# Will this change to a Trainium2 kernel pass its check?

The kernel runs 3 model parts in a row (gte, moonl, ernie) on the 8 cores of one Trainium2 chip. It is written with Tile and Bass and kept as a source tree under src/, which a build step joins into one file. The check builds it, runs it in the instruction-level simulator with the race detector on, and compares the outputs with a reference. The source before the change passes.

## The change

~~~diff
--- a/src/common/exchange.py
+++ b/src/common/exchange.py
@@ -1,10 +1,12 @@
 from src.common.kit import CORES
 GROUPS = [list(range(CORES))]
-def exchange(kit, moves, lane="a"):
+def exchange(kit, moves, lane="a", behind=None):
     with kit.tc.collective(replica_groups=GROUPS, shared_outs=[m[1] for m in moves], sems=len(moves), stream=lane) as cc:
         incs = []
         for (kind, out, src, pattern, sizes), sem in zip(moves, cc.sems):
             incs.append(cc.remote_dma_broadcast_einops(out, src, remote_sem=sem, sizes=sizes, **{kind: pattern}))
+            if behind:
+                kit.late.append((cc.triggers[-1], behind))
         for (_, out, _, _, _), sem, inc in zip(moves, cc.sems, incs):
             cc.wait_inc(sem, inc, acquire=[out])
 def gather(out, src):
--- a/src/common/kit.py
+++ b/src/common/kit.py
@@ -10,7 +10,7 @@
 class Kit:
     def __init__(self, tc, ins, outs, arena):
         self.tc, self.nc, self.ins, self.outs, self.arena = tc, tc.nc, ins, outs, arena
-        self.turns = {}
+        self.turns, self.late = {}, []
         self.marks = {}
     def turn(self, name):
         self.turns[name] = self.turns.get(name, -1) + 1
--- a/src/gte/finish.py
+++ b/src/gte/finish.py
@@ -1,7 +1,6 @@
 from src.common.exchange import exchange, gather
 from src.common.ffn import add_shares
 from src.common.kit import Alu
-from src.common.order import wait_for
 from src.common.transpose import columns_to_rows
 from src.gte.config import SPAN, SPANS
 from src.gte.output import norm
@@ -13,9 +12,8 @@
         norm(kit, y, None, x, s, "gte_g_m", "gte_b_m")
 def send(kit):
     rows = kit.sb("gte_y_tok")
-    (copy,) = columns_to_rows(kit, rows[:], kit.sb("gte_y")[:], 3)
-    wait_for(kit, copy, kit.marks["moonl_queries"])
+    columns_to_rows(kit, rows[:], kit.sb("gte_y")[:], 3)
     every = kit.sb("gte_y_all")
-    exchange(kit, [gather(every[:], rows[:])], "out")
+    exchange(kit, [gather(every[:], rows[:])], "out", behind="moonl_queries")
     kit.nc.sync.dma_start(out=kit.outs[0][:, :].rearrange("(i r) d -> i r d", r=8), in_=every[:])
 
--- a/src/gte/load.py
+++ b/src/gte/load.py
@@ -37,21 +37,23 @@
         ps = kit.ps(6 + c, [P, 8, TOKENS], BF16)
         for s in range(8):
             nc.tensor.transpose(ps[:, s, :], rep[:, c, s, :], kit.mats["ident"][:TOKENS, :TOKENS])
-        copy(out[:, c, :], ps[:].rearrange("p s i -> p (s i)"))
-    nc.scalar.copy(kit.sb("gte_cs_own")[:], out[:, :, bass.ds(kit.half_act * QUERIES, QUERIES)])
+        copy(out[:, c, :].rearrange("p (i s) -> p i s", s=8), ps[:].rearrange("p s i -> p i s"))
+        nc.scalar.copy(kit.sb("gte_cs_own")[:, c, :].rearrange("p (s i) -> p s i", s=4), ps[:, bass.ds(kit.half_act * 4, 4), :])
 def bias_columns(kit):
     ps = kit.ps(7, [P, 4], BF16)
     kit.nc.tensor.transpose(ps[:], kit.sb("gte_bias_rows")[:], kit.mats["ident"][:4, :4])
     kit.nc.vector.tensor_copy(kit.sb("gte_bias")[:], ps[:])
 def columns(kit, tile):
-    nc, rows = kit.nc, kit.sb(f"gte_rows{tile}")
+    nc, rows, cols = kit.nc, kit.sb(f"gte_rows{tile}"), kit.sb("gte_cols")
     ps = kit.ps(tile % 2, [P, TILES, P], BF16)
     for k in range(TILES):
         nc.tensor.transpose(ps[:, k, :], rows[:].rearrange("t (p k) -> t k p", k=TILES)[:, k, :], kit.mats["ident"])
-    copy = nc.scalar.copy if tile % 2 else nc.vector.tensor_copy
-    out = kit.sb("gte_cols")[:].rearrange("p k (s i) -> p k s i", s=8)
-    for k in range(0, TILES, 3):
-        copy(out[:, k : k + 3, :, 16 * tile : 16 * tile + 16], ps[:, k : k + 3, :].rearrange("p k (i s) -> p k s i", s=8))
+    for k, copy in ((0, nc.vector.tensor_copy), (3, nc.scalar.copy)):
+        copy(cols[:, k : k + 3, tile * P : (tile + 1) * P], ps[:, k : k + 3, :])
+def half_columns(kit, tile):
+    src = kit.sb("gte_cols")[:, :, tile * P : (tile + 1) * P].rearrange("p k (i s) -> p k s i", s=8)
+    out = kit.sb("gte_cols_own")[:].rearrange("p k (s i) -> p k s i", s=4)[:, :, :, 16 * tile : 16 * tile + 16]
+    kit.nc.scalar.copy(out, src[:, :, bass.ds(kit.half_act * 4, 4), :])
 def own_columns(kit):
     nc, bias, w, x = kit.nc, kit.sb("gte_bias_v"), (kit.sb("gte_w_o"), kit.sb("gte_w_o_rest")), kit.sb("gte_x")
     ps = kit.ps(3, [P, 2, GROUPS], BF16)
--- a/src/gte/plan.py
+++ b/src/gte/plan.py
@@ -1,5 +1,5 @@
 from src.common.kit import BF16, F32, P
-from src.common.stages import G_ATT, G_END, G_FFN, G_OUT, G_QKV, LOAD, M_ATT, M_OUT
+from src.common.stages import G_ATT, G_END, G_FFN, G_OUT, G_QKV, LOAD, M_OUT, M_QKV
 from src.gte.config import ALL, COLS, GROUPS, HEADS, KEY_TILES, QUERIES, SPAN, SPANS, TILES, TOKENS, WIDTH
 def bufs(buf):
     weights = [buf(f"gte_w_{w}", (P, TILES, COLS), BF16, LOAD, G_ATT) for w in ("k", "q", "v")]
@@ -17,7 +17,7 @@
         ]
     return weights + spans + [
         *(buf(f"gte_rows{tile}", (P, WIDTH), BF16, LOAD, G_QKV) for tile in range(KEY_TILES)),
-        buf("gte_cols", (P, TILES, ALL), BF16, LOAD, G_ATT),
+        buf("gte_cols", (P, TILES, ALL), BF16, LOAD, G_QKV),
         buf("gte_x_tok", (TOKENS, WIDTH), BF16, LOAD, G_ATT),
         buf("gte_x", (P, TILES, TOKENS), BF16, G_ATT, G_OUT),
         buf("gte_cs_tok", (TOKENS, 2, 8, 32), BF16, LOAD, G_QKV),
@@ -30,8 +30,9 @@
         buf("gte_bias_v", (P, 2, GROUPS), BF16, G_ATT, G_ATT),
         buf("gte_x_plus", (P, TILES, TOKENS), F32, G_ATT, G_OUT),
         buf("gte_half", (P, 2), F32, LOAD, G_ATT),
-        buf("gte_raw0", (P, 1, QUERIES), BF16, G_QKV, G_QKV),
-        buf("gte_raw1", (P, 1, QUERIES), BF16, G_QKV, G_QKV),
+        *(buf(f"gte_raw_k{i}", (P, 2, P), BF16, G_QKV, G_QKV) for i in range(2)),
+        *(buf(f"gte_raw_q{i}", (P, 1, QUERIES), BF16, G_QKV, G_QKV) for i in range(2)),
+        buf("gte_cols_own", (P, TILES, QUERIES), BF16, G_QKV, G_QKV),
         buf("gte_k", (P, 2, ALL), BF16, G_QKV, G_ATT),
         buf("gte_v", (P, KEY_TILES, COLS), BF16, G_QKV, G_ATT),
         buf("gte_q", (P, HEADS, QUERIES), BF16, LOAD, G_ATT),
@@ -50,7 +51,7 @@
         buf("gte_x1", (P, TILES, TOKENS), F32, G_OUT, G_END),
         buf("gte_sum2", (P, TILES, TOKENS), F32, G_FFN, G_END),
         buf("gte_y", (P, TILES, TOKENS), BF16, G_END, M_OUT),
-        buf("gte_y_tok", (TOKENS, WIDTH), BF16, M_ATT, M_OUT),
-        buf("gte_y_all", (TOKENS, 8, WIDTH), BF16, M_ATT, M_OUT),
+        buf("gte_y_tok", (TOKENS, WIDTH), BF16, M_QKV, M_OUT),
+        buf("gte_y_all", (TOKENS, 8, WIDTH), BF16, M_QKV, M_OUT),
     ]
 
--- a/src/gte/qkv.py
+++ b/src/gte/qkv.py
@@ -1,43 +1,49 @@
-import concourse.bass as bass
 from concourse.mybir import EngineType
 from src.common.kit import Act, P
 from src.common.rope import turn
 from src.gte.config import COLS, HEADS, KEY_TILES, QUERIES, TILES, place
-from src.gte.load import angles, bias_columns, columns
-PIECES = (("k", 0, 0), ("k", 1, 0), ("k", 0, 1), ("k", 1, 1), ("q", 0, 0), ("q", 1, 0))
-def _project(kit, n):
-    (which, tile, half), nc, cols = PIECES[n], kit.nc, kit.sb("gte_cols")
-    w, ps, column = kit.sb(f"gte_w_{which}"), kit.ps(2 + n % 2, [P, 1, QUERIES]), 2 * (which == "k") + tile
-    own = bass.ds(kit.half_pe * QUERIES, QUERIES) if which == "q" else slice(half * QUERIES, (half + 1) * QUERIES)
+from src.gte.load import angles, bias_columns, columns, half_columns
+def _keys(kit, n):
+    nc, cols, w, raw = kit.nc, kit.sb("gte_cols"), kit.sb("gte_w_k"), kit.sb(f"gte_raw_k{n % 2}")
+    ps = kit.ps(2 + n % 2, [P, 2, P])
+    for tile in range(2):
+        for k in range(TILES):
+            nc.tensor.matmul(ps[:, tile, :], lhsT=w[:, k, 64 * tile : 64 * tile + P], rhs=cols[:, k, n * P : (n + 1) * P], start=k == 0, stop=k == TILES - 1)
+        nc.scalar.activation(raw[:, tile, :], ps[:, tile, :], Act.Identity, bias=kit.sb("gte_bias")[:, 2 + tile : 3 + tile])
+def _turn_keys(kit, n):
+    at = slice(n * P, (n + 1) * P)
+    turn(kit, kit.sb(f"gte_raw_k{n % 2}")[:], kit.mats["gte_swap"], kit.sb("gte_cs")[:, :, at], 4 + n % 2, (f"turn_one{n % 2}", f"turn_two{n % 2}"),
+         [(slice(0, P), kit.sb("gte_k")[:, :, at])])
+def _values(kit, n):
+    nc, cols, w = kit.nc, kit.sb("gte_cols"), kit.sb("gte_w_v")
+    ps = kit.ps(6 + n % 2, [P, COLS])
     for k in range(TILES):
-        nc.tensor.matmul(ps[:, 0, :], lhsT=w[:, k, 64 * tile : 64 * tile + P], rhs=cols[:, k, own], start=k == 0, stop=k == TILES - 1)
-    nc.scalar.activation(kit.sb(f"gte_raw{n % 2}")[:], ps[:], Act.Identity, bias=kit.sb("gte_bias")[:, column : column + 1])
-def _turn(kit, n):
-    which, tile, half = PIECES[n]
-    if which == "k":
-        writes = [(slice(0, P), kit.sb("gte_k")[:, tile : tile + 1, half * QUERIES : (half + 1) * QUERIES])]
-        cs = kit.sb("gte_cs")[:, :, half * QUERIES : (half + 1) * QUERIES]
-    else:
-        writes = [(place(h)[1], kit.sb("gte_q")[place(h)[1], h : h + 1, :]) for h in range(HEADS) if place(h)[0] == tile]
-        cs = kit.sb("gte_cs_own")
-    turn(kit, kit.sb(f"gte_raw{n % 2}")[:], kit.mats["gte_swap"], cs, 4 + n % 2, (f"turn_one{n % 2}", f"turn_two{n % 2}"), writes)
-def _values(kit, tile):
-    nc, cols, w = kit.nc, kit.sb("gte_cols"), kit.sb("gte_w_v")
-    ps = kit.ps(tile % 2, [P, COLS])
+        nc.tensor.matmul(ps[:], lhsT=cols[:, k, n * P : (n + 1) * P], rhs=w[:, k, :], start=k == 0, stop=k == TILES - 1)
+    nc.vector.tensor_copy(kit.sb("gte_v")[:, n, :], ps[:])
+def _queries(kit, tile):
+    nc, cols, w = kit.nc, kit.sb("gte_cols_own"), kit.sb("gte_w_q")
+    ps = kit.ps(2 + (KEY_TILES + tile) % 2, [P, 1, QUERIES])
     for k in range(TILES):
-        nc.tensor.matmul(ps[:], lhsT=cols[:, k, tile * P : (tile + 1) * P], rhs=w[:, k, :], start=k == 0, stop=k == TILES - 1)
-    nc.scalar.copy(kit.sb("gte_v")[:, tile, :], ps[:])
+        nc.tensor.matmul(ps[:, 0, :], lhsT=w[:, k, 64 * tile : 64 * tile + P], rhs=cols[:, k, :], start=k == 0, stop=k == TILES - 1)
+    nc.scalar.activation(kit.sb(f"gte_raw_q{tile}")[:], ps[:], Act.Identity, bias=kit.sb("gte_bias")[:, tile : tile + 1])
+def _turn_queries(kit, tile):
+    writes = [(place(h)[1], kit.sb("gte_q")[place(h)[1], h : h + 1, :]) for h in range(HEADS) if place(h)[0] == tile]
+    n = (KEY_TILES + tile) % 2
+    turn(kit, kit.sb(f"gte_raw_q{tile}")[:], kit.mats["gte_swap"], kit.sb("gte_cs_own"), 4 + n, (f"turn_one{n}", f"turn_two{n}"), writes)
 def qkv(kit):
     with kit.tc.manual_schedule(engines={EngineType.PE, EngineType.Activation, EngineType.DVE}):
         angles(kit)
-        for tile in range(KEY_TILES):
-            columns(kit, tile)
         bias_columns(kit)
-        _project(kit, 0)
-        for n in range(len(PIECES)):
-            if n + 1 < len(PIECES):
-                _project(kit, n + 1)
-            _turn(kit, n)
-            if n < KEY_TILES:
-                _values(kit, n)
+        for n in range(KEY_TILES):
+            columns(kit, n)
+            if n:
+                _turn_keys(kit, n - 1)
+            _keys(kit, n)
+            half_columns(kit, n)
+            _values(kit, n)
+        _queries(kit, 0)
+        _turn_keys(kit, KEY_TILES - 1)
+        _queries(kit, 1)
+        for tile in range(2):
+            _turn_queries(kit, tile)
 
--- a/src/schedule.py
+++ b/src/schedule.py
@@ -1,6 +1,7 @@
 from src.common.arena import Arena, Buf
 from src.common.consts import const_bufs, consts, set_consts, warm
 from src.common.kit import BF16, Kit
+from src.common.order import wait_for
 from src.common.scratch import scratch_bufs
 from src.common.stages import E_END
 from src.common.stream import Stream, weight
@@ -37,11 +38,11 @@
     kit = Kit(tc, ins, outs, Arena(tc, stack, bufs))
     kit.vec, kit.tables, kit.stream = vec, Tables(kit), Stream(kit)
     stage = Stages(kit)
-    kit.half_pe, kit.half_act = tc.nc.tensor.partition_id() // 4, tc.nc.scalar.partition_id() // 4
+    kit.half_act = tc.nc.scalar.partition_id() // 4
     kit.me = tc.nc.gpsimd.partition_id()
     kit.half = kit.me // 4
     (ident, swaps), (tiles, angles) = consts(kit), gte_load.tokens(kit)
-    stage.stream(None, ident, angles, tiles, gte_load.projection(kit, "k"), gte_load.biases(kit), swaps, gte_load.projection(kit, "q"), gte_load.projection(kit, "v"))
+    stage.stream(None, ident, angles, tiles[:1], gte_load.projection(kit, "k"), gte_load.biases(kit), tiles[1:2], gte_load.projection(kit, "v"), swaps, tiles[2:], gte_load.projection(kit, "q"))
     kit.me_sync = tc.nc.sync.partition_id()
     stage.fence()
     kit.tables.switch(EXP_LN)
@@ -67,12 +68,12 @@
     stage("moonl latents", moonl_qkv.normed, moonl_qkv.latents)
     stage.fence()
     stage("ernie keys", ernie_cache.transposes(2, 4), warm_up(6))
+    stage("gte send", gte_finish.send)
     stage.fence()
     stage("moonl heads", moonl_qkv.heads)
     stage.fence()
     stage("moonl attention", moonl_attention.attention)
     stage.fence()
-    stage("gte send", gte_finish.send)
     stage.stream("moonl_queries", *weights("ernie", "q"))
     stage("warm", warm_up(6))
     stage("moonl output", moonl_output.output)
@@ -93,6 +94,8 @@
     stage("ernie ffn", ernie_ffn.ffn, warm_up(6))
     stage.fence()
     stage("ernie finish", ernie_finish.finish)
+    for inst, mark in kit.late:
+        wait_for(kit, inst, kit.marks[mark])
 def weights(layer, *names):
     return [f"{layer}_w_{n}" for n in names]
 def warm_up(count):
~~~

## Review

This look opens src/schedule.py to see the order of stages, where fences lie, and where the moved stage "gte send" stands.

~~~text
$ cat -n src/schedule.py | sed -n '1,80p'
1	from src.common.arena import Arena, Buf
2	from src.common.consts import const_bufs, consts, set_consts, warm
3	from src.common.kit import BF16, Kit
4	from src.common.scratch import scratch_bufs
5	from src.common.stages import E_END
6	from src.common.stream import Stream, weight
7	from src.common.tables import EXP_LN, Tables
8	from src.common.vectors import Vectors
9	from src.ernie import attention as ernie_attention
10	from src.ernie import cache as ernie_cache
11	from src.ernie import ffn as ernie_ffn
12	from src.ernie import finish as ernie_finish
13	from src.ernie import load as ernie_load
14	from src.ernie import output as ernie_output
15	from src.ernie import plan as ernie_plan
16	from src.ernie import qkv as ernie_qkv
17	from src.gte import attention as gte_attention
18	from src.gte import ffn as gte_ffn
19	from src.gte import finish as gte_finish
20	from src.gte import load as gte_load
21	from src.gte import output as gte_output
22	from src.gte import plan as gte_plan
23	from src.gte import qkv as gte_qkv
24	from src.moonl import attention as moonl_attention
25	from src.moonl import ffn as moonl_ffn
26	from src.moonl import finish as moonl_finish
27	from src.moonl import load as moonl_load
28	from src.moonl import output as moonl_output
29	from src.moonl import plan as moonl_plan
30	from src.moonl import qkv as moonl_qkv
31	VECTORS = (("gte_g_a", 768), ("gte_b_a", 768), ("gte_g_m", 768), ("gte_b_m", 768), ("moonl_g_a", 1024), ("moonl_g_c", 256),
32	           ("moonl_g_m", 1024), ("ernie_g_a", 1024), ("ernie_g_m", 1024))
33	def run(tc, ins, outs, stack):
34	    vec = Vectors(VECTORS)
35	    bufs = const_bufs(Buf, E_END) + scratch_bufs(Buf) + vec.bufs(Buf, E_END)
36	    bufs += gte_plan.bufs(Buf) + moonl_plan.bufs(Buf) + ernie_plan.bufs(Buf)
37	    kit = Kit(tc, ins, outs, Arena(tc, stack, bufs))
38	    kit.vec, kit.tables, kit.stream = vec, Tables(kit), Stream(kit)
39	    stage = Stages(kit)
40	    kit.half_pe, kit.half_act = tc.nc.tensor.partition_id() // 4, tc.nc.scalar.partition_id() // 4
41	    kit.me = tc.nc.gpsimd.partition_id()
42	    kit.half = kit.me // 4
43	    (ident, swaps), (tiles, angles) = consts(kit), gte_load.tokens(kit)
44	    stage.stream(None, ident, angles, tiles, gte_load.projection(kit, "k"), gte_load.biases(kit), swaps, gte_load.projection(kit, "q"), gte_load.projection(kit, "v"))
45	    kit.me_sync = tc.nc.sync.partition_id()
46	    stage.fence()
47	    kit.tables.switch(EXP_LN)
48	    stage("gte prepare", set_consts, warm_up(8))
49	    stage.fence()
50	    stage("gte small", gte_load.clear, gte_load.load_own, moonl_load.clear, vec.load, moonl_load.load, ernie_load.load)
51	    stage.stream(None, gte_load.output_weight(kit), *weights("gte", "gate", "up", "down"), *weights("moonl", "kv", "lift", "q", "o", "gate", "up", "down"))
52	    stage("gte qkv", gte_qkv.qkv)
53	    stage("gte attention", gte_attention.attention)
54	    stage.fence()
55	    stage("prepare", turn_vectors, gte_load.own_columns)
56	    stage.fence()
57	    stage("gte output", gte_output.output)
58	    stage("prepare", moonl_load.turn_weight, moonl_load.prepare, ernie_load.prepare, warm_up(8))
59	    stage.fence()
60	    stage("gte ffn", gte_ffn.ffn)
61	    stage.stream("gte_ffn", "ernie_keys", *weights("ernie", "k", "v"))
62	    stage.fence()
63	    stage("ernie keys", ernie_cache.transposes(0, 2))
64	    stage.fence()
65	    stage("gte finish", gte_finish.finish)
66	    stage.stream("gte_finish1", "ernie_vals")
67	    stage("moonl latents", moonl_qkv.normed, moonl_qkv.latents)
68	    stage.fence()
69	    stage("ernie keys", ernie_cache.transposes(2, 4), warm_up(6))
70	    stage.fence()
71	    stage("moonl heads", moonl_qkv.heads)
72	    stage.fence()
73	    stage("moonl attention", moonl_attention.attention)
74	    stage.fence()
75	    stage("gte send", gte_finish.send)
76	    stage.stream("moonl_queries", *weights("ernie", "q"))
77	    stage("warm", warm_up(6))
78	    stage("moonl output", moonl_output.output)
79	    stage("ernie keys", ernie_cache.transposes(4, 6), warm_up(4))
80	    stage.fence()
~~~

The order is clear: before the change gte send followed moonl attention; now it precedes the fence before moonl heads. This look opens the rest of src/schedule.py: how are stages, streams and fences built?

~~~text
$ cat -n src/schedule.py | sed -n '80,150p'
80	    stage.fence()
81	    stage("moonl ffn", moonl_ffn.ffn)
82	    stage.stream("moonl_ffn", ernie_load.output_weight(kit, 0), ernie_load.output_weight(kit, 1))
83	    stage.fence()
84	    stage("moonl finish", moonl_finish.first)
85	    stage.stream("moonl_finish0", *weights("ernie", "gate", "up", "down"))
86	    stage("ernie qkv", ernie_qkv.normed, ernie_qkv.queries_and_keys, ernie_qkv.values)
87	    stage.fence()
88	    stage("ernie attention", ernie_attention.attention)
89	    stage("ernie output", ernie_output.output)
90	    stage.fence()
91	    stage("moonl send", moonl_finish.second, moonl_finish.send)
92	    stage.fence()
93	    stage("ernie ffn", ernie_ffn.ffn, warm_up(6))
94	    stage.fence()
95	    stage("ernie finish", ernie_finish.finish)
96	def weights(layer, *names):
97	    return [f"{layer}_w_{n}" for n in names]
98	def warm_up(count):
99	    return lambda kit: warm(kit, count, 7)
100	def turn_vectors(kit):
101	    kit.vec.turn(kit, 3)
102	class Stages:
103	    def __init__(self, kit):
104	        self.kit = kit
105	    def __call__(self, name, *parts):
106	        with self.kit.nc.named_scope(name.replace(" ", "_")):
107	            for part in parts:
108	                part(self.kit)
109	    def fence(self):
110	        self.kit.tc.no_sync_barrier()
111	    def stream(self, gate, *loads, queue=None):
112	        flat = []
113	        for load in loads:
114	            flat += load_of(self.kit, load) if isinstance(load, str) else load
115	        with self.kit.nc.named_scope(f"stream_{gate}"):
116	            return self.kit.stream.window(f"stream_{gate}", flat, self.kit.marks.get(gate), queue)
117	def load_of(kit, name):
118	    if name in ("ernie_keys", "ernie_vals"):
119	        return ernie_load.cache(kit, name, name.replace("keys", "k_past").replace("vals", "v_past"))
120	    return weight(kit, name)
~~~

Where do wait_for, the marks and the exchanges stand in src/?

~~~text
$ grep -rnE 'wait_for|marks|\.late|half_pe|half_act|triggers|exchange\(' src
src/gte/output.py:14:                kit.marks.setdefault("gte_output", mm)
src/gte/output.py:20:        exchange(kit, [gather(kit.sb(f"gte_x1_all{s}")[:], half[:])], "ab"[s])
src/gte/finish.py:4:from src.common.order import wait_for
src/gte/finish.py:17:    wait_for(kit, copy, kit.marks["moonl_queries"])
src/gte/finish.py:19:    exchange(kit, [gather(every[:], rows[:])], "out")
src/gte/attention.py:54:    exchange(kit, [scatter(kit.sb("gte_mix_recv")[:], kit.sb("gte_mix")[:])], "a")
src/gte/attention.py:56:    exchange(kit, [scatter(kit.sb("gte_mix_rest_recv")[:], kit.sb("gte_mix_rest")[:])], "b")
src/gte/ffn.py:14:        exchange(kit, [scatter(kit.sb(f"gte_recv{s}")[:], part[:])], "ab"[s])
src/gte/load.py:41:    nc.scalar.copy(kit.sb("gte_cs_own")[:], out[:, :, bass.ds(kit.half_act * QUERIES, QUERIES)])
src/gte/qkv.py:11:    own = bass.ds(kit.half_pe * QUERIES, QUERIES) if which == "q" else slice(half * QUERIES, (half + 1) * QUERIES)
src/ernie/output.py:12:    exchange(kit, [gather(kit.sb("ernie_x1_all")[:], x1[:])])
src/ernie/ffn.py:25:    exchange(kit, [gather(kit.sb("ernie_recv")[:], part[:])])
src/moonl/output.py:20:        exchange(kit, [gather(kit.sb(f"moonl_h2_all{s}")[:], h2[:])], "ab"[s])
src/moonl/finish.py:17:    exchange(kit, [gather(every[:], rows[:])], "out")
src/moonl/attention.py:42:    exchange(kit, [scatter(kit.sb("moonl_mix_recv")[:], out[:])])
src/moonl/ffn.py:14:        exchange(kit, [scatter(kit.sb(f"moonl_recv{s}")[:], part[:])], "ab"[s])
src/moonl/qkv.py:17:        exchange(kit, [gather(kit.sb(f"moonl_h_all{half}")[:], h[:, 4 * half : 4 * half + 4, :].rearrange("p t n -> p (t n)"))], lane)
src/moonl/qkv.py:33:    exchange(kit, [gather(kit.sb("moonl_lat_all")[:], lat[:]), gather(kit.sb("moonl_k_rot_all")[ROPED], k_rot)])
src/moonl/qkv.py:42:            kit.marks.setdefault("moonl_queries", mm)
src/schedule.py:40:    kit.half_pe, kit.half_act = tc.nc.tensor.partition_id() // 4, tc.nc.scalar.partition_id() // 4
src/schedule.py:67:    stage("moonl latents", moonl_qkv.normed, moonl_qkv.latents)
src/schedule.py:116:            return self.kit.stream.window(f"stream_{gate}", flat, self.kit.marks.get(gate), queue)
src/common/kit.py:14:        self.marks = {}
src/common/stream.py:2:from src.common.order import wait_for
src/common/stream.py:20:            wait_for(self.kit, section, gate)
src/common/order.py:8:def wait_for(kit, later, earlier):
src/common/ffn.py:12:                kit.marks.setdefault(f"{cfg.name}_ffn", mm)
src/common/ffn.py:28:        kit.marks.setdefault(name, mm)
src/common/exchange.py:3:def exchange(kit, moves, lane="a"):
~~~

The grep did not show what wait_for does; it is defined at src/common/order.py line 8. This look asks: what edge does wait_for add, and of which kind?

~~~text
$ cat -n src/common/order.py | sed -n '1,60p'
1	from concourse import mybir
2	_DATA = mybir.DependencyReason.DATA
3	SYNC = mybir.DependencyInfo(mybir.DependencyClass.Sync, _DATA)
4	NO_SYNC = mybir.DependencyInfo(mybir.DependencyClass.NoSync, _DATA)
5	def _inst(x):
6	    inner = getattr(x, "ins", None)
7	    return inner if hasattr(inner, "name") else x
8	def wait_for(kit, later, earlier):
9	    kit.tc.add_manual_dep(_inst(later), _inst(earlier).name, SYNC)
10	def issue_behind(kit, later, earlier):
11	    kit.tc.add_manual_dep(_inst(later), _inst(earlier).name, NO_SYNC)
~~~

wait_for adds a Sync data dependency from the later instruction on the earlier one. This look opens src/moonl/qkv.py: which instruction is the mark moonl_queries at line 42?

~~~text
$ cat -n src/moonl/qkv.py | sed -n '1,80p'
1	from concourse.mybir import EngineType
2	from src.common.exchange import exchange, gather
3	from src.common.kit import Act, Alu, P
4	from src.common.norm import inverse_rms, scale
5	from src.common.project import project
6	from src.common.rope import turn
7	from src.moonl.config import ALL, BLOCKS, DIMS, EPS, FIRST, LATENT, NOPE, OF_GTE, OWN, ROPE, ROPED, TILES, TOKENS, WIDTH, source
8	def normed(kit):
9	    x, h, rstd = kit.sb("gte_y"), kit.sb("moonl_h"), kit.sb("rstd0")[:, :TOKENS]
10	    squares = kit.sb("square0")[:, : OF_GTE * TOKENS].rearrange("p (t n) -> p t n", n=TOKENS)
11	    own = x[:, :, FIRST:]
12	    kit.nc.vector.tensor_tensor(out=squares, in0=own, in1=own, op=Alu.mult)
13	    inverse_rms(kit, rstd, squares, [source(t) for t in range(TILES)], WIDTH, EPS, 0)
14	    gain = kit.vec.col("moonl_g_a")
15	    scale(kit, h[:], own, gain, rstd, "ffn_act0")
16	    for half, lane in enumerate("bc"):
17	        exchange(kit, [gather(kit.sb(f"moonl_h_all{half}")[:], h[:, 4 * half : 4 * half + 4, :].rearrange("p t n -> p (t n)"))], lane)
18	def latents(kit):
19	    nc, w, h, lat, raw = kit.nc, kit.sb("moonl_w_kv"), kit.sb("moonl_h"), kit.sb("moonl_lat"), kit.sb("moonl_raw_k")
20	    ps, rot = kit.ps(1, [P, 2, TOKENS]), kit.ps(2, [P, 1, TOKENS])
21	    project(kit, ps, TILES, lambda k, m: w[:, k, m * P : (m + 1) * P], lambda k: h[:, k, :])
22	    for k in range(TILES):
23	        nc.tensor.matmul(rot[ROPED, 0, :], lhsT=w[:, k, LATENT:], rhs=h[:, k, :], start=k == 0, stop=k == TILES - 1)
24	    squares = kit.sb("half0")[:, : 2 * TOKENS].rearrange("p (t n) -> p t n", n=TOKENS)
25	    nc.scalar.activation(squares, ps[:], Act.Square)
26	    rstd = kit.sb("mean")[:, :TOKENS]
27	    inverse_rms(kit, rstd, squares, range(2), LATENT, EPS, 0)
28	    gain = kit.vec.col("moonl_g_c")
29	    scale(kit, lat[:].rearrange("p (t n) -> p t n", n=TOKENS), ps[:], gain, rstd, "ffn_act1")
30	    nc.scalar.copy(raw[ROPED], rot[ROPED])
31	    k_rot = kit.sb("moonl_k_rot")[ROPED]
32	    turn(kit, raw[ROPED], kit.mats["moonl_swap"], kit.sb("moonl_cs"), 3, ("turn_one0", "turn_two0"), [(ROPED, k_rot.unsqueeze(1))], ROPED)
33	    exchange(kit, [gather(kit.sb("moonl_lat_all")[:], lat[:]), gather(kit.sb("moonl_k_rot_all")[ROPED], k_rot)])
34	def queries(kit):
35	    nc, w, every, q, raw = kit.nc, kit.sb("moonl_w_q_turned"), [kit.sb(f"moonl_h_all{i}") for i in range(2)], kit.sb("moonl_q"), kit.sb("moonl_raw_q")
36	    banks = [kit.ps(4 + part, [P, ALL]) for part in range(2)]
37	    for part, (low, high) in enumerate(((0, P), (P, OWN * DIMS))):
38	        for k in range(TILES):
39	            h = every[k // 4][:, :, k % 4 * TOKENS : (k % 4 + 1) * TOKENS].rearrange("p r (j i) -> p j r i", j=BLOCKS)
40	            out = banks[part][: high - low, :].rearrange("p (j r i) -> p j r i", j=BLOCKS, r=8)
41	            mm = nc.tensor.matmul(out, lhsT=w[:, k, low:high], rhs=h, start=k == 0, stop=k == TILES - 1)
42	            kit.marks.setdefault("moonl_queries", mm)
43	        if part == 0:
44	            nc.scalar.copy(raw[NOPE:], banks[0][NOPE:].unsqueeze(1))
45	            lift_keys(kit)
46	            rows = slice(NOPE, P)
47	            writes = [(slice(NOPE + ROPE * n, NOPE + ROPE * (n + 1)), q[ROPED, n : n + 1, :]) for n in range(OWN)]
48	            turn(kit, raw[rows], kit.mats["moonl_swap"], kit.sb("moonl_cs_all"), 6, ("turn_one0", "turn_two0"), writes, rows)
49	    for part in range(2):
50	        nc.scalar.copy(q[:NOPE, part, :], banks[part][:NOPE])
51	def lift_keys(kit):
52	    nc, w, lat, keys = kit.nc, kit.sb("moonl_w_lift"), kit.sb("moonl_lat_tiles"), kit.sb("moonl_k")
53	    every, rot = kit.sb("moonl_lat_all"), kit.sb("moonl_k_rot_all")
54	    for k in range(2):
55	        src = by_block(every[:, :, k * TOKENS : (k + 1) * TOKENS])
56	        nc.vector.tensor_copy(lat[:, k].rearrange("p j (r i) -> p j r i", r=8), src)
57	    for h in range(OWN):
58	        ps = kit.ps(h, [NOPE, ALL])
59	        for k in range(2):
60	            nc.tensor.matmul(ps[:], lhsT=w[:, k, h * P : h * P + NOPE], rhs=lat[:, k].rearrange("p j n -> p (j n)"), start=k == 0, stop=k == 1)
61	        nc.vector.tensor_copy(keys[:NOPE, h, :], ps[:])
62	        nc.gpsimd.tensor_copy(blocks(keys[ROPED, h, :]), by_block(rot[ROPED]))
63	def lift_values(kit):
64	    nc, w, lat = kit.nc, kit.sb("moonl_w_lift"), kit.sb("moonl_lat_tiles")
65	    ps = kit.ps(2, [P, BLOCKS, OWN, 64])
66	    for j in range(BLOCKS):
67	        for k in range(2):
68	            cols = w[:, k, :].rearrange("p (h c) -> p h c", h=OWN)[:, :, NOPE:]
69	            nc.tensor.matmul(ps[:, j], lhsT=lat[:, k, j, :], rhs=cols, start=j == 0 and k == 0, stop=k == 1, skip_group_check=True)
70	    nc.scalar.copy(kit.sb("moonl_v")[:], ps[:].rearrange("p j h c -> p j (h c)"))
71	def heads(kit):
72	    with kit.tc.manual_schedule(engines={EngineType.PE}):
73	        queries(kit)
74	        lift_values(kit)
75	def by_block(view):
76	    return view.rearrange("p r (j i) -> p j r i", j=BLOCKS)
77	def blocks(tile):
78	    return tile.rearrange("p (j r i) -> p j r i", j=BLOCKS, r=8)
~~~

The mark is the first query matmul, src/moonl/qkv.py line 41. Which files in the libraries define the collective context, its triggers list, add_manual_dep and no_sync_barrier?

~~~text
$ grep -rnE 'def collective|\.triggers|triggers:|def remote_dma_broadcast_einops|def wait_inc|def add_manual_dep|def no_sync_barrier|def manual_schedule' lib/concourse
(library or docs, not printed)
~~~

The library search pointed to lib/concourse/tile.py: triggers is a field at line 713, appended at lines 1007 and 1104. This look reads lines 945 to 1012: on which engine does the trigger sit?

~~~text
$ cat -n lib/concourse/tile.py | sed -n '945,1012p'
(library or docs, not printed)
~~~

The trigger is a gpsimd (Pool) instruction carrying an issue-order token. The mark now comes later in trace order and behind the fence. The question for lib/concourse/tile_rust.pyi around line 824 is what order no_sync_barrier sets between instructions before and after it, and on which engines.

~~~text
$ cat -n lib/concourse/tile_rust.pyi | sed -n '805,850p'
(library or docs, not printed)
~~~

The stub says that, within one basic block, the fence keeps earlier-traced code ahead of later code on every engine, without waits. It names two exceptions: inside the body of a tile_critical section the call has no effect, and where a strict barrier follows the fence, any loop, branch or block() traced behind that strict barrier is no longer held. The send is now before a fence and its mark behind it. What do the pages of docs say of no_sync_barrier and of add_manual_dep?

~~~text
$ grep -rnE 'no_sync_barrier|add_manual_dep|manual dep|traced later' docs
(library or docs, not printed)
~~~

What does the page on Tile in docs say of cycles of dependencies and of deadlock found at build?

~~~text
$ grep -rnE '[Cc]ycle of|dependency cycle|a cycle|deadlock|backward|later instruction' docs/trainium-docs/programming-models/02-tile.md
(library or docs, not printed)
~~~

The grep pointed to docs 02-tile.md line 206, on manual schedules: the build ends in a deadlock where, in the written order of an engine, an instruction lacks a pool slot whose sole release comes from an instruction written behind it on that engine. The changed column layout is decided by its readers. This look opens src/gte/attention.py: does the attention read gte_k, gte_v and gte_q in a key order that the change keeps consistent?

~~~text
$ cat -n src/gte/attention.py | sed -n '1,60p'
1	from concourse.mybir import EngineType
2	from src.common.exchange import exchange, scatter
3	from src.common.kit import Alu, P
4	from src.common.softmax import add_rows, diagonal, exponentials, inverse_sums, mix_values, negative_max
5	from src.gte.config import KEY_TILES, QUERIES, SCALE, place
6	UNITS = [[(h, q, 128, 0)] for h in range(2) for q in (0, 128)] + [[(0, 256, 64, 0), (1, 256, 64, 64)]]
7	UNITS += [[(2, 0, 128, 0)], [(2, 128, 128, 0)], [(2, 256, 64, 0)]]
8	def maxima(kit, u):
9	    nc, q, keys, low = kit.nc, kit.sb("gte_q"), kit.sb("gte_k"), kit.sb("gte_max")
10	    ps = kit.ps(2 * (kit.turn("maxima") % 2), [P, 2, 512], banks=2)
11	    rows = sum(n for _, _, n, _ in UNITS[u])
12	    for head, first, n, at in UNITS[u]:
13	        for half in range(2):
14	            nc.tensor.matmul(ps[at : at + n, half, :QUERIES], lhsT=q[:, head, first : first + n], rhs=keys[:, place(head)[0], half * QUERIES : (half + 1) * QUERIES], start=True, stop=True)
15	    negative_max(kit, low[:rows, u : u + 1], ps[:rows, :, :QUERIES])
16	    diagonal(kit, kit.sb("gte_diag")[:, u, :], low[:, u : u + 1], P)
17	def weights(kit, head, tile):
18	    nc, q, keys, diag = kit.nc, kit.sb("gte_q"), kit.sb("gte_k"), kit.sb("gte_diag")
19	    ps = kit.ps(4 + kit.turn("weights") % 2, [P, QUERIES])
20	    nc.tensor.matmul(ps[:], lhsT=keys[:, place(head)[0], tile * P : (tile + 1) * P], rhs=q[:, head, :], start=True, stop=False, skip_group_check=True)
21	    for u, parts in enumerate(UNITS):
22	        for h, first, n, at in parts:
23	            if h == head:
24	                add_rows(kit, ps[:, first : first + n], diag[:, u, at : at + n], P)
25	    exponentials(kit, kit.sb("gte_p")[:, head, tile, :], ps[:], SCALE)
26	def accumulate(kit, heads, acc, tile):
27	    v, p = kit.sb("gte_v"), kit.sb("gte_p")
28	    for i, head in enumerate(heads):
29	        mix_values(kit, acc, i, v[:, tile, head * 64 : head * 64 + 64], p[:, head, tile, :], tile == 0, tile == KEY_TILES - 1, one_bank=False)
30	def finish(kit, acc, out, inverse, rows):
31	    half = kit.sb("gte_half")
32	    inverse_sums(kit, inverse, acc[:rows, 1])
33	    for h in range(2):
34	        slots = out[:, 4 * h : 4 * h + 4, :].rearrange("p s i -> p (s i)")
35	        kit.nc.vector.scalar_tensor_tensor(out=slots, in0=acc[:rows, 0], scalar=half[:rows, h : h + 1], in1=inverse, op0=Alu.mult, op1=Alu.mult)
36	ORDER = "M4 M0 M1 W00 M2 W01 W02 M3 W03 W04 M5 W10 W11 M6 A0 W12 A1 M7 W13 A2 W14 A3 W20 A4 W21 W22 B0 W23 B1 W24 B2 B3 B4"
37	def attention(kit):
38	    acc = rest = None
39	    with kit.tc.manual_schedule(engines={EngineType.PE}):
40	        for step in ORDER.split():
41	            kind, at = step[0], [int(c) for c in step[1:]]
42	            if kind == "M":
43	                maxima(kit, *at)
44	            elif kind == "W":
45	                weights(kit, *at)
46	            elif kind == "A":
47	                acc = acc or kit.ps(6, [P, 2, 512], banks=2)
48	                accumulate(kit, (0, 1), acc[:, :, :QUERIES], *at)
49	            else:
50	                rest = rest or kit.ps(0, [P, 2, 512], banks=2)
51	                accumulate(kit, (2,), rest[:, :, :QUERIES], *at)
52	            if step == "A4":
53	                finish(kit, acc[:, :, :QUERIES], kit.sb("gte_mix")[:], kit.sb("gte_inv0")[:], P)
54	    exchange(kit, [scatter(kit.sb("gte_mix_recv")[:], kit.sb("gte_mix")[:])], "a")
55	    finish(kit, rest[:, :, :QUERIES], kit.sb("gte_mix_rest")[:], kit.sb("gte_inv1")[:], 64)
56	    exchange(kit, [scatter(kit.sb("gte_mix_rest_recv")[:], kit.sb("gte_mix_rest")[:])], "b")
~~~

The attention takes the maxima over both halves of the keys, and its weights and its mix of the values go by the same key tile, so natural key order stays consistent. A last point is the place of the fence in the traced block: does any control flow, block or critical section in src/ put the send and the first query matmul into different basic blocks, where the fence would not bind them?

~~~text
$ grep -rnE 'tile_critical|For_i|\.block\(|\.If\(|Switch|strict_bb|no_sync_barrier|issue_after|high_priority' src
src/schedule.py:110:        self.kit.tc.no_sync_barrier()
src/common/stream.py:10:        with self.kit.tc.tile_critical(name=name, done=done) as section:
~~~

One critical section exists, in stream.py line 10; the fence at schedule.py 110 stands in straight code. Does the loop of send, fence and query matmul stop the changed kernel?

## Verdict

1. The change traces "gte send" before the fence that precedes "moonl heads", and at the end of run makes its trigger wait for the mark moonl_queries.
2. Before, the send stood behind moonl attention, and its copy waited for a matmul traced earlier.
3. Now the trigger (Pool, tile.py line 989) depends, by a Sync edge from order.py line 9, on the first query matmul (moonl/qkv.py lines 41 and 42), traced after the fence. By tile_rust.pyi lines 821 to 824 the fence holds, on all engines and without waits, the code traced earlier in its basic block in front of the later code; the exceptions named there are a tile_critical body and a loop, branch or block() behind a later strict barrier. So trigger precedes fence, fence precedes matmul, matmul precedes trigger: a loop. The grep found one critical section, in stream.py, and no loop or block in src/ around the two instructions.
4. The fence's edges lie in Rust and were not read. If it bound engines only separately, the loop would be open; this is the weakest link.
5. Key layout: gte_k, gte_v and gte_cs all take natural token order, and attention pairs keys and values by the same tile (attention.py lines 20 and 29). Queries keep the (s i) order. This looks consistent.
6. The arena placement was not computed, so out of memory stays open. PSUM banks and the new stream order in qkv were not followed to the end and stay open.
7. The loop weighs most: the scheduler likely stops with a deadlock.

Forecast: deadlock.

## The check

~~~text
tile_stack_gte_moonl_ernie.py: 43 modules, 1380 lines
E   concourse.bass_interp.DeadlockException: Deadlock detected!
1 failed
~~~

## Finding the cause

The check stopped with DeadlockException, "Deadlock detected!". This look asks what check.log says of it: is it the build's scheduler, and which instructions or slots does it name as parked?

~~~text
$ grep -rnE '[Dd]eadlock|waiting|stuck|parked|Sem|barrier|Barrier|\.py:[0-9]+: ' check.log
2:Core 0, ins I-1388, InstRemoteDMABroadcastHostgenTriggerAnt from src/common/exchange.py:7 deadlocked waiting for instruction I-1398, InstMatmult from src/moonl/qkv.py:41 to complete in instruction I-1388
3:Core 0, ins I-1389, InstRemoteWaitInc from src/common/exchange.py:11 deadlocked waiting for instruction I-1388, InstRemoteDMABroadcastHostgenTriggerAnt from src/common/exchange.py:7 to complete in instruction I-1389
4:Core 0, ins I-1390, InstDMACopy from src/gte/finish.py:18 deadlocked waiting for instruction I-1389, InstRemoteWaitInc from src/common/exchange.py:11 to complete in instruction I-1390
5:Core 0, ins I-1391, InstTileBarrier from src/schedule.py:113 deadlocked waiting for instruction I-1388, InstRemoteDMABroadcastHostgenTriggerAnt from src/common/exchange.py:7 to start in instruction I-1391
6:Core 0, ins I-1391, InstTileBarrier from src/schedule.py:113 deadlocked waiting for instruction I-1389, InstRemoteWaitInc from src/common/exchange.py:11 to start in instruction I-1391
7:Core 0, ins I-1391, InstTileBarrier from src/schedule.py:113 deadlocked waiting for instruction I-1390, InstDMACopy from src/gte/finish.py:18 to start in instruction I-1391
8:Core 0, ins I-1394, InstTileManualSchedule from src/moonl/qkv.py:72 deadlocked waiting for instruction I-1391, InstTileBarrier from src/schedule.py:113 to start in instruction I-1394
9:Core 0, ins I-1398, InstMatmult from src/moonl/qkv.py:41 deadlocked waiting for instruction I-1391, InstTileBarrier from src/schedule.py:113 to start in instruction I-1398
10:Core 0, ins I-1399, InstMatmult from src/moonl/qkv.py:41 deadlocked waiting for instruction I-1398, InstMatmult from src/moonl/qkv.py:41 to start in instruction I-1399
11:Core 0, ins I-1399, InstMatmult from src/moonl/qkv.py:41 deadlocked waiting for instruction I-1391, InstTileBarrier from src/schedule.py:113 to start in instruction I-1399
12:Core 0, ins I-1400, InstMatmult from src/moonl/qkv.py:41 deadlocked waiting for instruction I-1399, InstMatmult from src/moonl/qkv.py:41 to start in instruction I-1400
13:Core 0, ins I-1400, InstMatmult from src/moonl/qkv.py:41 deadlocked waiting for instruction I-1391, InstTileBarrier from src/schedule.py:113 to start in instruction I-1400
14:Core 0, ins I-1401, InstMatmult from src/moonl/qkv.py:41 deadlocked waiting for instruction I-1400, InstMatmult from src/moonl/qkv.py:41 to start in instruction I-1401
15:Core 0, ins I-1401, InstMatmult from src/moonl/qkv.py:41 deadlocked waiting for instruction I-1391, InstTileBarrier from src/schedule.py:113 to start in instruction I-1401
16:Core 0, ins I-1402, InstMatmult from src/moonl/qkv.py:41 deadlocked waiting for instruction I-1401, InstMatmult from src/moonl/qkv.py:41 to start in instruction I-1402
17:Core 0, ins I-1402, InstMatmult from src/moonl/qkv.py:41 deadlocked waiting for instruction I-1391, InstTileBarrier from src/schedule.py:113 to start in instruction I-1402
[cut]
~~~

check.log answers that the stop is at build: the trigger I-1388 waits for matmul I-1398 to complete, I-1398 for barrier I-1391 to start, and I-1391 for I-1388 to start. Does tracing the send behind that fence remove the loop?

check.log lines 2, 5 and 9 name the loop. The send's trigger I-1388 (src/common/exchange.py line 7) waits for matmul I-1398 (src/moonl/qkv.py line 41) to complete. That matmul waits for the barrier I-1391, the fence in src/schedule.py, to start. The barrier waits for I-1388 to start. Two parts of the change together bring this about: stage "gte send" was placed in front of the fence before "moonl heads", and the loop over kit.late at the end of run makes the trigger wait for the mark moonl_queries, which is set behind that fence. Tile's scheduler can start none of the three. Tracing the send directly behind the fence keeps its wait, its trigger and its place ahead of the heads, but takes the barrier out of the loop.

~~~diff
--- a/src/schedule.py
+++ b/src/schedule.py
@@ -68,8 +68,8 @@
     stage("moonl latents", moonl_qkv.normed, moonl_qkv.latents)
     stage.fence()
     stage("ernie keys", ernie_cache.transposes(2, 4), warm_up(6))
+    stage.fence()
     stage("gte send", gte_finish.send)
-    stage.fence()
     stage("moonl heads", moonl_qkv.heads)
     stage.fence()
     stage("moonl attention", moonl_attention.attention)
~~~

The build likely finishes, because the trigger then stands behind the same fence as the first query matmul and ahead of no fence that this matmul needs. The run likely passes, since gte_y_tok and gte_y_all are already planned from M_QKV and the send's bank 3 is not among the banks named in the heads code.

~~~text
tile_stack_gte_moonl_ernie.py: 43 modules, 1380 lines
E   concourse.bass_interp.DeadlockException: Deadlock detected!
E   Tile moonl_lat_tiles_1407 (needed by I-1408, InstTensorCopy from src/moonl/qkv.py:56) is waiting for a slot of tag 'offset=159744 bytes=2048 bufs=1 align_bytes=32' of pool 'arena' (bufs=1); all of that tag's slots are held by moonl_cs_all_921.
E   If the tiles on a line above must be live at the same time, raise bufs= for their tag or give some of them another tag.
E   If tiles on the same bytes must be live at the same time, give one of them other bytes, for example with offset= or a larger ring window.
Core 0 deadlocked waiting for tile slot moonl_lat_tiles_1407 (space=SB, bytes=262144, tag=Some("offset=159744 bytes=2048 bufs=1 align_bytes=32_arena_95")) in I-1408
Core 0 deadlocked waiting for tile slot moonl_lat_tiles_1407 (space=SB, bytes=262144, tag=Some("offset=159744 bytes=2048 bufs=1 align_bytes=32_arena_95")) in I-1409
(cores stuck: [0]; every core's waits and its program are in check.log)
1 failed
~~~

The barrier no longer stands in a loop; the stop now names moonl_lat_tiles (planned from M_ATT) waiting for the bytes of moonl_cs_all (planned to M_QKV). Does check.log name any other tile that waits for a slot?

~~~text
$ grep -rnE 'tile slot|waiting for a slot|held by|to release|released' check.log
19416:Core 0 deadlocked waiting for tile slot moonl_lat_tiles_1407 (space=SB, bytes=262144, tag=Some("offset=159744 bytes=2048 bufs=1 align_bytes=32_arena_95")) in instruction I-1408
19417:Core 0 deadlocked waiting for tile slot moonl_lat_tiles_1407 (space=SB, bytes=262144, tag=Some("offset=159744 bytes=2048 bufs=1 align_bytes=32_arena_95")) in instruction I-1409
19591:E   Tile moonl_lat_tiles_1407 (needed by I-1408, InstTensorCopy from src/moonl/qkv.py:56) is waiting for a slot of tag 'offset=159744 bytes=2048 bufs=1 align_bytes=32' of pool 'arena' (bufs=1); all of that tag's slots are held by moonl_cs_all_921.
~~~

The two tiles meet in the heads code. Which lines of src/moonl use moonl_cs_all and moonl_lat_tiles, so that the first and last use of each can be set against the plan?

~~~text
$ grep -rnE 'moonl_cs_all|moonl_lat_tiles|moonl_v\b|moonl_h_all|moonl_raw_q|moonl_w_lift|moonl_lat_all|moonl_mix|moonl_h2_all' src/moonl
src/moonl/output.py:7:    nc, w, mix, x = kit.nc, kit.sb("moonl_w_o"), kit.sb("moonl_mix_recv"), kit.sb("gte_y")
src/moonl/output.py:20:        exchange(kit, [gather(kit.sb(f"moonl_h2_all{s}")[:], h2[:])], "ab"[s])
src/moonl/plan.py:9:            buf(f"moonl_h2_all{s}", (P, 8, TILES * SPAN), BF16, M_ATT, M_FFN),
src/moonl/plan.py:18:        buf("moonl_w_lift", (P, 2, 256), BF16, LOAD, M_QKV),
src/moonl/plan.py:28:        buf("moonl_cs_all", (P, 2, ALL), BF16, LOAD, M_QKV),
src/moonl/plan.py:34:        buf("moonl_raw_q", (P, 1, ALL), BF16, M_QKV, M_QKV),
src/moonl/plan.py:35:        buf("moonl_lat_all", (P, 8, 2 * TOKENS), BF16, G_END, M_ATT),
src/moonl/plan.py:37:        *(buf(f"moonl_h_all{half}", (P, 8, TILES // 2 * TOKENS), BF16, G_END, M_QKV) for half in range(2)),
src/moonl/plan.py:38:        buf("moonl_lat_tiles", (P, 2, BLOCKS, P), BF16, M_ATT, M_ATT),
src/moonl/plan.py:41:        buf("moonl_v", (P, BLOCKS, OWN * 64), BF16, M_ATT, M_ATT),
src/moonl/plan.py:46:        buf("moonl_mix", (P, 8, TOKENS), BF16, M_ATT, M_OUT),
src/moonl/plan.py:47:        buf("moonl_mix_recv", (P, 8, TOKENS), BF16, M_QKV, M_OUT),
src/moonl/attention.py:23:    values, p = kit.sb("moonl_v"), kit.sb("moonl_p")
src/moonl/attention.py:28:    inverse, out = kit.sb("moonl_inv"), kit.sb("moonl_mix")
src/moonl/attention.py:42:    exchange(kit, [scatter(kit.sb("moonl_mix_recv")[:], out[:])])
src/moonl/ffn.py:7:        x, hid, part = kit.sb(f"moonl_h2_all{s}"), kit.sb(f"moonl_hid{s}"), kit.sb(f"moonl_part{s}")
src/moonl/load.py:20:    nc, tok, rep, out = kit.nc, kit.sb("moonl_all_tok"), kit.sb("moonl_all_rep"), kit.sb("moonl_cs_all")
src/moonl/qkv.py:17:        exchange(kit, [gather(kit.sb(f"moonl_h_all{half}")[:], h[:, 4 * half : 4 * half + 4, :].rearrange("p t n -> p (t n)"))], lane)
src/moonl/qkv.py:33:    exchange(kit, [gather(kit.sb("moonl_lat_all")[:], lat[:]), gather(kit.sb("moonl_k_rot_all")[ROPED], k_rot)])
src/moonl/qkv.py:35:    nc, w, every, q, raw = kit.nc, kit.sb("moonl_w_q_turned"), [kit.sb(f"moonl_h_all{i}") for i in range(2)], kit.sb("moonl_q"), kit.sb("moonl_raw_q")
src/moonl/qkv.py:48:            turn(kit, raw[rows], kit.mats["moonl_swap"], kit.sb("moonl_cs_all"), 6, ("turn_one0", "turn_two0"), writes, rows)
src/moonl/qkv.py:52:    nc, w, lat, keys = kit.nc, kit.sb("moonl_w_lift"), kit.sb("moonl_lat_tiles"), kit.sb("moonl_k")
src/moonl/qkv.py:53:    every, rot = kit.sb("moonl_lat_all"), kit.sb("moonl_k_rot_all")
src/moonl/qkv.py:64:    nc, w, lat = kit.nc, kit.sb("moonl_w_lift"), kit.sb("moonl_lat_tiles")
src/moonl/qkv.py:70:    nc.scalar.copy(kit.sb("moonl_v")[:], ps[:].rearrange("p j h c -> p j (h c)"))
~~~

The slot messages name no other tile. src/moonl/qkv.py reads moonl_cs_all at line 48, after lift_keys has written moonl_lat_tiles at line 56. Does planning moonl_lat_tiles from M_QKV, so that the two get different bytes, cure this second stop?

The build now stops on a slot: moonl_lat_tiles, needed by the copy at src/moonl/qkv.py line 56, waits for offset 159744, held by moonl_cs_all. In queries, lift_keys is called at line 45 and turn reads moonl_cs_all only at line 48. The manual order of PE puts the matmuls of lift_keys, which read moonl_lat_tiles, ahead of the matmuls traced after them. So the later turn cannot run and free the bytes. The plan in src/moonl/plan.py gives moonl_cs_all until M_QKV and moonl_lat_tiles from M_ATT, hence the arena may let them share. In the passing source no stop came of this; the changed lifetimes and new tiles in src/gte/plan.py likely moved the placement so that they now share. moonl_lat_tiles is truly in use while moonl_cs_all still is, so their planned stages should overlap; planning moonl_lat_tiles from M_QKV does that.

~~~diff
--- a/src/moonl/plan.py
+++ b/src/moonl/plan.py
@@ -35,7 +35,7 @@
         buf("moonl_lat_all", (P, 8, 2 * TOKENS), BF16, G_END, M_ATT),
         buf("moonl_k_rot_all", (P, 8, TOKENS), BF16, G_END, M_ATT),
         *(buf(f"moonl_h_all{half}", (P, 8, TILES // 2 * TOKENS), BF16, G_END, M_QKV) for half in range(2)),
-        buf("moonl_lat_tiles", (P, 2, BLOCKS, P), BF16, M_ATT, M_ATT),
+        buf("moonl_lat_tiles", (P, 2, BLOCKS, P), BF16, M_QKV, M_ATT),
         buf("moonl_k", (P, OWN, ALL), BF16, LOAD, M_ATT),
         buf("moonl_q", (P, OWN, ALL), BF16, LOAD, M_ATT),
         buf("moonl_v", (P, BLOCKS, OWN * 64), BF16, M_ATT, M_ATT),
~~~

The plan keeps moonl_lat_tiles apart from every tile live at M_QKV, moonl_cs_all included, at a cost of 2 * 4 * 128 * 2 = 2048 bytes there, the size the message prints. The build likely finishes and the run likely passes; a newly shifted placement could still uncover another such pair.

~~~text
tile_stack_gte_moonl_ernie.py: 43 modules, 1380 lines
Relative error of output 0 in the simulator: 3.689e-03
Relative error of output 1 in the simulator: 6.508e-03
Relative error of output 2 in the simulator: 8.012e-03
1 passed
~~~

The fix was run again with one part left out at a time (lines of the changed kernel):
- src/moonl/plan.py:38: needed; without it: E   concourse.bass_interp.DeadlockException: Deadlock detected!
- src/schedule.py:71: not needed, the check passes without it.
- src/schedule.py:72: needed; without it: E   concourse.bass_interp.DeadlockException: Deadlock detected!

What is left of the fix, which passes:

~~~diff
--- a/src/moonl/plan.py
+++ b/src/moonl/plan.py
@@ -35,7 +35,7 @@
         buf("moonl_lat_all", (P, 8, 2 * TOKENS), BF16, G_END, M_ATT),
         buf("moonl_k_rot_all", (P, 8, TOKENS), BF16, G_END, M_ATT),
         *(buf(f"moonl_h_all{half}", (P, 8, TILES // 2 * TOKENS), BF16, G_END, M_QKV) for half in range(2)),
-        buf("moonl_lat_tiles", (P, 2, BLOCKS, P), BF16, M_ATT, M_ATT),
+        buf("moonl_lat_tiles", (P, 2, BLOCKS, P), BF16, M_QKV, M_ATT),
         buf("moonl_k", (P, OWN, ALL), BF16, LOAD, M_ATT),
         buf("moonl_q", (P, OWN, ALL), BF16, LOAD, M_ATT),
         buf("moonl_v", (P, BLOCKS, OWN * 64), BF16, M_ATT, M_ATT),
--- a/src/schedule.py
+++ b/src/schedule.py
@@ -69,7 +69,6 @@
     stage.fence()
     stage("ernie keys", ernie_cache.transposes(2, 4), warm_up(6))
     stage("gte send", gte_finish.send)
-    stage.fence()
     stage("moonl heads", moonl_qkv.heads)
     stage.fence()
     stage("moonl attention", moonl_attention.attention)
~~~

## Why

In src/schedule.py the change traces "gte send" before the fence ahead of "moonl heads", while kit.late makes its trigger wait for the matmul at src/moonl/qkv.py line 41, behind that fence. The first check.log shows the loop: trigger I-1388 waits for matmul I-1398, that for barrier I-1391, and that for I-1388.

The first try's forecast did not set the planned lifetimes against the heads code: moonl_lat_tiles waited for bytes held by moonl_cs_all, which queries reads after calling lift_keys. Planning moonl_lat_tiles from M_QKV as well passed; leaving out either that or the fence's removal deadlocked. What moved the placement was not isolated.

In these runs, a waiter traced before a fence with its target behind it deadlocked; the source with the target traced first passed, as did the final version with no fence between them.

Read before the verdict: src/schedule.py:1-80, src/schedule.py:80-150, src/common/order.py:1-60, src/moonl/qkv.py:1-80, lib/concourse/tile.py:945-1012, lib/concourse/tile_rust.pyi:805-850, src/gte/attention.py:1-60.
